# Will this change to a Trainium2 kernel pass its check?

The kernel runs 3 model parts in a row (cnx2, whispe, mpt1b) on the 8 cores of one Trainium2 chip. It is written with Tile and Bass and kept as a source tree under src/, which a build step joins into one file. The check builds it, runs it in the instruction-level simulator with the race detector on, and compares the outputs with a reference. The source before the change passes.

## The change

~~~diff
--- a/src/common/root.py
+++ b/src/common/root.py
@@ -2,6 +2,8 @@
 from concourse.replica_groups import get_cc_xor_peer_info
 from src.common.consts import BF
 PARTS = {"y0": (0, 4, (0, 64)), "y0B": (512, 2, (0, 32)), "y10": (0, 2, (0, 64)), "y11": (256, 2, (32, 96))}
+PLAN = {"land_y10": ("kt", 0, [128, 2, 1024], BF), "land_y11": ("kt", 4096, [128, 2, 1024], BF)}
+ARRIVALS = tuple(PLAN)
 def few(mask, n):
     bits = [1 << b for b in range(16) if mask >> b & 1][:n]
     assert len(bits) == n, (mask, n)
@@ -10,9 +12,8 @@
     def __init__(self, g):
         self.g = g
         self.bufs = {n: g.nc.dram_tensor(f"root_{n}", [128 * PARTS[n][1], 1024], BF) for n in ("y0", "y0B")}
-        self.land = {n: g.nc.dram_tensor(f"land_{n}", [128 * PARTS[n][1], 1024], BF, addr_space="Shared") for n in ("y10", "y11")}
     def arrivals(self):
-        return [b[:, :] for b in (*self.bufs.values(), *self.land.values())]
+        return [b[:, :] for b in self.bufs.values()]
     def collect(self, name, src, engines):
         cc, sem, buf, (_, tiles, starts) = self.g.ex.cc, self.g.ex.slot(), self.bufs[name], PARTS[name]
         places = buf[:, :].rearrange("(t r i) (h c) -> r h t i c", r=8, i=16, h=2)
@@ -25,14 +26,18 @@
                 cc.wait_inc(sem, 16 * engines, acquire=[buf[:, :]])
     def store(self, name, out):
         first, tiles, _ = PARTS[name]
+        for _ in self.only():
+            self.g.nc.sync.dma_start(out=out[first:first + 128 * tiles, :], in_=self.bufs[name][:, :])
+    def gather(self, name, src):
+        land, (_, tiles, starts) = self.g.t[f"land_{name}"], PARTS[name]
+        for h in range(2):
+            self.g.ex.gather(land[:, :, 512 * h:512 * h + 512], src[starts[h]:starts[h] + 16 * tiles, :], "R (t i) c -> S (R i) t c", sizes={"t": tiles}, final=True)
+    def only(self):
         for arm in self.g.tc.SwitchCoreId([mybir.EngineType.SP], n=128):
             if arm.logical % 8 == 0:
-                self.g.nc.sync.dma_start(out=out[first:first + 128 * tiles, :], in_=self.bufs[name][:, :])
-    def gather(self, name, src):
-        land, (_, tiles, starts) = self.land[name], PARTS[name]
-        for h in range(2):
-            self.g.ex.gather(land[:, 512 * h:512 * h + 512], src[starts[h]:starts[h] + 16 * tiles, :], "R (t i) c -> S (t R i) c", sizes={"t": tiles}, final=True, exact_deps=True)
+                yield
     def store_gathered(self, name, out):
         first, tiles, _ = PARTS[name]
-        self.g.nc.sync.dma_start(out=out[first:first + 128 * tiles, :], in_=self.land[name][:, :])
+        for _ in self.only():
+            self.g.nc.sync.dma_start(out=out[first:first + 128 * tiles, :].rearrange("(t p) c -> p t c", p=128), in_=self.g.t[f"land_{name}"][:])
 
--- a/src/main.py
+++ b/src/main.py
@@ -24,7 +24,7 @@
     with ExitStack() as stack:
         arena = Arena(nc, stack)
         t = {}
-        for plan in (consts.PLAN, plan1.PLAN, plan2.PLAN, plan3.PLAN):
+        for plan in (consts.PLAN, plan1.PLAN, plan2.PLAN, plan3.PLAN, root.PLAN):
             t.update(arena.place_all(plan))
         g = SimpleNamespace(
             nc=nc, tc=tc, ins=ins, outs=outs, t=t, banks=arena.banks, lanes=Lanes(tc), stream=Stream(tc),
@@ -32,7 +32,7 @@
         )
         g.root = root.Root(g)
         stack.enter_context(tc.manual_schedule())
-        arrivals = [t[n][:] for n in plan1.ARRIVALS + plan2.ARRIVALS + plan3.ARRIVALS] + g.root.arrivals()
+        arrivals = [t[n][:] for n in plan1.ARRIVALS + plan2.ARRIVALS + plan3.ARRIVALS + root.ARRIVALS] + g.root.arrivals()
         g.ex = Exchange(stack.enter_context(tc.collective(replica_groups=GROUPS, shared_outs=arrivals, sems=40)), nc)
         run(g)
 
--- a/src/mpt1b/mix.py
+++ b/src/mpt1b/mix.py
@@ -27,18 +27,15 @@
     m = dve.mark(nc.vector.tensor_tensor(t["vT3"][:], t["vT3"][:], b_d[:, :128], ALU.mult))
     s.done(m, t["vT3"], b_d)
     pe.wait(*m_p)
-def cache(g, s, b_m, part):
+def cache(g, s, b_m):
     t, L, nc = g.t, g.lanes, g.nc
     caches, pT = [t[f"V{c}"] for c in range(8)], t["pT3"]
-    for b in range(32 * part, 32 * part + 32):
+    for b in range(64):
         for q in range(2):
             m = nc.tensor.matmul(b_m[:, 2 * b:2 * b + 2], caches[b // PER][:, b % PER, q, :], pT[:, q, b, :], start=(q == 0), stop=(q == 1))
     m = L.pe.mark(m)
-    s.done(m, *caches[4 * part:4 * part + 4], pT, b_m)
-    return m
-def total(g, s, b_m, after):
-    t, L, nc = g.t, g.lanes, g.nc
-    L.dve.wait(after)
+    s.done(m, *caches, pT, b_m)
+    L.dve.wait(m)
     by_head = lambda a: a.rearrange("p (h b) -> p h b", h=2)
     m = L.dve.mark(nc.vector.tensor_tensor(by_head(t["mix3"][:]), by_head(t["vT3"][:]), b_m[:, :128].rearrange("p (b h) -> p h b", h=2), ALU.add))
     s.done(m, t["mix3"], t["vT3"], b_m)
--- a/src/mpt1b/out.py
+++ b/src/mpt1b/out.py
@@ -28,6 +28,7 @@
     s.done(m, t["y2"], t["ry2"], t["y1r"])
 def store(g):
     rows = g.outs[2][:, :].rearrange("s (r q c) -> q s r c", q=2, c=128)
-    for q in range(2):
-        g.nc.scalar.dma_start(out=rows[q], in_=g.t["y2"][64 * q:64 * q + 64, :, :])
+    for _ in g.root.only():
+        for q in range(2):
+            g.nc.sync.dma_start(out=rows[q], in_=g.t["y2"][64 * q:64 * q + 64, :, :])
 
--- a/src/schedule.py
+++ b/src/schedule.py
@@ -104,7 +104,6 @@
         a.value(s, 0, m_v)
         a.keep(s, 0)
     a.send_first()
-    g.root.collect("y0", t["y0"], 4)
     g.ex.known(*(t[n] for n in ("K3", "K4", "K5", "K6", "wqkv2", "wq3", "wo2a", "wo2b")))
     st.issue("load.w3", g.mlp2 + g.w3[1:2] + g.K[7:], sent=[t["mixA"]])
 def first_rows(g):
@@ -183,9 +182,7 @@
     with L.section("mpt1b.gap") as s:
         flip(g, s, 7, ring="late", dve_too=False)
         warm(g, s, 6, b[4], t["wdn2"])
-    st.issue("gate.y0", [], sent=[t["hsBa"]])
-    g.root.store("y0", g.outs[0])
-    st.issue("load.V", g.V + load3.out_weights(g))
+    st.issue("load.V", g.V + load3.out_weights(g), sent=[t["hsBa"]])
 def next_token(g):
     t, b, L = g.t, g.banks, g.lanes
     with L.section("mpt1b.queries") as s:
@@ -193,6 +190,7 @@
         m, _ = pair_norm(g, s, "_3", t["y1A"][:], t["z3"], t["y1A"], [m])
         m = qkv3.channels(g, s, b[1:3], [m])
         qkv3.queries(g, s, b[0], m)
+    g.root.collect("y0", t["y0"], 8)
     with L.section("mpt1b.scores") as s:
         m_v = fold3(g, s, "v")
         mlp.up(g, s, (b[4], b[5], b[7], b[3]))
@@ -202,28 +200,26 @@
         with L.section(f"whispe.down{c}") as s:
             mlp.down(g, s, c)
         mlp.send(g, c)
+    g.stream.issue("gate.y0", [], sent=[t["yp22"]])
+    for n in ("y0", "y0B"):
+        g.root.store(n, g.outs[0])
     g.ex.known(*(t[f"V{c}"] for c in range(8)))
     with L.section("mpt1b.mix") as s:
         mix3.weights(g, s, b[0], b[2], (*m, qkv3.values(g, s, b[1], m_v)))
-        mix3.cache(g, s, b[6], 0)
-    with L.section("whispe.total0") as s:
-        mlp.total(g, s, 0, b[4])
-    with L.section("mpt1b.mix2") as s:
-        mix3.total(g, s, b[6], mix3.cache(g, s, b[6], 1))
+        mix3.cache(g, s, b[6])
     mix3.send(g)
-    g.root.gather("y10", t["y10"])
 def end(g):
     t, b, L = g.t, g.banks, g.lanes
-    with L.section("whispe.total1") as s:
-        mlp.total(g, s, 1, b[4])
-    g.root.gather("y11", t["y11"])
+    for c in range(2):
+        with L.section(f"whispe.total{c}") as s:
+            mlp.total(g, s, c, b[4])
+        g.root.gather(f"y1{c}", t[f"y1{c}"])
     with L.section("mpt1b.project") as s:
         out3.residual(g, s, (b[1], b[3]))
         out3.project(g, s, b[0])
     out3.send(g)
     for c in range(2):
         g.root.store_gathered(f"y1{c}", g.outs[1])
-    g.root.store("y0B", g.outs[0])
     with L.section("mpt1b.finish") as s:
         out3.finish(g, s)
     out3.store(g)
~~~

## Review

The diff places land_y10 and land_y11 by root.PLAN in a region named "kt", at offsets 0 and 4096, where gathers formerly landed in DRAM. Which other plans place tiles in "kt"?

~~~text
$ grep -rnE '"kt"|class Arena|def place_all|def place\b|ARRIVALS|def only|SwitchCoreId' src
src/mpt1b/plan.py:6:    **{f"KT{c}": ("kt", 4096 * c, [128, PER, 2, 2, 64], BF) for c in range(CHUNKS)},
src/mpt1b/plan.py:18:ARRIVALS = ("rmix3", "ry2")
src/main.py:35:        arrivals = [t[n][:] for n in plan1.ARRIVALS + plan2.ARRIVALS + plan3.ARRIVALS] + g.root.arrivals()
src/cnx2/plan.py:20:ARRIVALS = (*(f"h1{c}" for c in range(OWN // ROWS)), "allp1", "yr10", "yr11", "yr12", "yr13")
src/common/arena.py:9:    ("kt", 32768),
src/common/arena.py:20:class Arena:
src/common/arena.py:26:    def place(self, name, region, at, shape, dtype):
src/common/arena.py:33:    def place_all(self, plan):
src/common/root.py:19:        for arm in self.g.tc.SwitchCoreId([mybir.EngineType.Pool], n=128):
src/common/root.py:28:        for arm in self.g.tc.SwitchCoreId([mybir.EngineType.SP], n=128):
src/whispe/plan.py:27:ARRIVALS = ("h2a", "h2b", "hma", "hmb", "yA", "rmixA", "rmix", "rypAa", "rypAb", "rsA", "yr20", "yr21", "yr22")
src/build.py:181:    def place(name):
~~~

Line 6 of src/mpt1b/plan.py answers: KT tiles start at 4096 times c in "kt", so land_y10 (2*1024*2 = 4096 bytes) lies on KT0 and land_y11 on KT1; that grep showed no other "kt" placement. From the diff's hunks in src/schedule.py: in what order do the last stages run, and which sections precede the gathers?

~~~text
$ cat -n src/schedule.py | sed -n '160,235p'
160	        a.keep(s, 5)
161	        a.value(s, 7)
162	        a.keep(s, 6)
163	        a.keep(s, 7)
164	    a.send()
165	def own_rows(g):
166	    t, b, st, L = g.t, g.banks, g.stream, g.lanes
167	    st.issue("load.wv", g.w3[2:], after=[t["rmix"]])
168	    with L.section("whispe.owned") as s:
169	        warm(g, s, 6, b[4], t["wdn2"])
170	        fold3(g, s, "k")
171	        mlp_first.owned(g, s, b[0])
172	    mlp_first.send_owned(g)
173	    with L.section("whispe.normB") as s:
174	        m = oproj(g, s, False, b[4])
175	        m, _ = pair_norm(g, s, "_B", b[4][:], t["zB"], b[4], [m], keep=t["x2B"])
176	        to_mlp = t["zB"], pair_blocks, (b[5], b[6]), [((t["hsBa"], t["hsBb"]), t["cols2"], config2.COL_GM, config2.COL_BM)], ([m], [m])
177	        to_channels(g, s, *to_mlp, chunks=(0,))
178	    with L.section("whispe.normB2") as s:
179	        to_channels(g, s, *to_mlp, chunks=(1,))
180	    for c in "ab":
181	        g.ex.gather(t["hm" + c][:], t["hsB" + c][:], "R p k c -> S p R k c")
182	    down1.send(g, 3)
183	    with L.section("mpt1b.gap") as s:
184	        flip(g, s, 7, ring="late", dve_too=False)
185	        warm(g, s, 6, b[4], t["wdn2"])
186	    st.issue("gate.y0", [], sent=[t["hsBa"]])
187	    g.root.store("y0", g.outs[0])
188	    st.issue("load.V", g.V + load3.out_weights(g))
189	def next_token(g):
190	    t, b, L = g.t, g.banks, g.lanes
191	    with L.section("mpt1b.queries") as s:
192	        m = mlp_first.total(g, s)
193	        m, _ = pair_norm(g, s, "_3", t["y1A"][:], t["z3"], t["y1A"], [m])
194	        m = qkv3.channels(g, s, b[1:3], [m])
195	        qkv3.queries(g, s, b[0], m)
196	    with L.section("mpt1b.scores") as s:
197	        m_v = fold3(g, s, "v")
198	        mlp.up(g, s, (b[4], b[5], b[7], b[3]))
199	        m = scores(g, s, b[1], b[2], lambda: merge(g, s, True, b[6]))
200	    g.root.collect("y0B", t["y0B"], 4)
201	    for c in range(3):
202	        with L.section(f"whispe.down{c}") as s:
203	            mlp.down(g, s, c)
204	        mlp.send(g, c)
205	    g.ex.known(*(t[f"V{c}"] for c in range(8)))
206	    with L.section("mpt1b.mix") as s:
207	        mix3.weights(g, s, b[0], b[2], (*m, qkv3.values(g, s, b[1], m_v)))
208	        mix3.cache(g, s, b[6], 0)
209	    with L.section("whispe.total0") as s:
210	        mlp.total(g, s, 0, b[4])
211	    with L.section("mpt1b.mix2") as s:
212	        mix3.total(g, s, b[6], mix3.cache(g, s, b[6], 1))
213	    mix3.send(g)
214	    g.root.gather("y10", t["y10"])
215	def end(g):
216	    t, b, L = g.t, g.banks, g.lanes
217	    with L.section("whispe.total1") as s:
218	        mlp.total(g, s, 1, b[4])
219	    g.root.gather("y11", t["y11"])
220	    with L.section("mpt1b.project") as s:
221	        out3.residual(g, s, (b[1], b[3]))
222	        out3.project(g, s, b[0])
223	    out3.send(g)
224	    for c in range(2):
225	        g.root.store_gathered(f"y1{c}", g.outs[1])
226	    g.root.store("y0B", g.outs[0])
227	    with L.section("mpt1b.finish") as s:
228	        out3.finish(g, s)
229	    out3.store(g)
~~~

Lines 195-219 of src/schedule.py show scores, down0-2 with sends, mix, total0, mpt1b.mix2 and mix3.send, then gather y10. Hazards so far: a remote landing over KT0/KT1, collect y0 reading later with 8 instead of 4, merged mix on b[6], and reordered SP waits. How do collect and few in src/common/root.py, named by the diff, count?

~~~text
$ cat -n src/common/root.py | sed -n '1,45p'
1	from concourse import mybir
2	from concourse.replica_groups import get_cc_xor_peer_info
3	from src.common.consts import BF
4	PARTS = {"y0": (0, 4, (0, 64)), "y0B": (512, 2, (0, 32)), "y10": (0, 2, (0, 64)), "y11": (256, 2, (32, 96))}
5	def few(mask, n):
6	    bits = [1 << b for b in range(16) if mask >> b & 1][:n]
7	    assert len(bits) == n, (mask, n)
8	    return sum(bits)
9	class Root:
10	    def __init__(self, g):
11	        self.g = g
12	        self.bufs = {n: g.nc.dram_tensor(f"root_{n}", [128 * PARTS[n][1], 1024], BF) for n in ("y0", "y0B")}
13	        self.land = {n: g.nc.dram_tensor(f"land_{n}", [128 * PARTS[n][1], 1024], BF, addr_space="Shared") for n in ("y10", "y11")}
14	    def arrivals(self):
15	        return [b[:, :] for b in (*self.bufs.values(), *self.land.values())]
16	    def collect(self, name, src, engines):
17	        cc, sem, buf, (_, tiles, starts) = self.g.ex.cc, self.g.ex.slot(), self.bufs[name], PARTS[name]
18	        places = buf[:, :].rearrange("(t r i) (h c) -> r h t i c", r=8, i=16, h=2)
19	        for arm in self.g.tc.SwitchCoreId([mybir.EngineType.Pool], n=128):
20	            rank = arm.logical % 8
21	            to = get_cc_xor_peer_info(arm.logical, rank, node_id_4=arm.node_id_4)
22	            for h in range(2):
23	                cc.remote_dma(places[rank, h], src[starts[h]:starts[h] + 16 * tiles, :], remote_sem=sem, pid=to.peer_pid, routing_id=to.peer_routing_id, dma_engine_mask=few(to.peer_dma_mask, engines))
24	            if rank == 0:
25	                cc.wait_inc(sem, 16 * engines, acquire=[buf[:, :]])
26	    def store(self, name, out):
27	        first, tiles, _ = PARTS[name]
28	        for arm in self.g.tc.SwitchCoreId([mybir.EngineType.SP], n=128):
29	            if arm.logical % 8 == 0:
30	                self.g.nc.sync.dma_start(out=out[first:first + 128 * tiles, :], in_=self.bufs[name][:, :])
31	    def gather(self, name, src):
32	        land, (_, tiles, starts) = self.land[name], PARTS[name]
33	        for h in range(2):
34	            self.g.ex.gather(land[:, 512 * h:512 * h + 512], src[starts[h]:starts[h] + 16 * tiles, :], "R (t i) c -> S (t R i) c", sizes={"t": tiles}, final=True, exact_deps=True)
35	    def store_gathered(self, name, out):
36	        first, tiles, _ = PARTS[name]
37	        self.g.nc.sync.dma_start(out=out[first:first + 128 * tiles, :], in_=self.land[name][:, :])
~~~

The diff's calls g.ex.gather, g.ex.slot, g.ex.known and g.stream.issue with sent= decide who waits and who increments; their owners are not yet known. Where are they defined, and which places name y0, y0B, y10, y11 and KT tiles?

~~~text
$ grep -rnE 'def (gather|slot|known|issue|send|send_first|total|wait|done|collect)\b|"y0B?"|"y1[01]"|f"y1\{|KT\{|g\.K\b|class (Exchange|Stream|Lanes)|"yp2[0-2]?|f"yp2|f"yr2' src
src/mpt1b/mix.py:39:def total(g, s, b_m, after):
src/mpt1b/mix.py:45:def send(g):
src/mpt1b/plan.py:6:    **{f"KT{c}": ("kt", 4096 * c, [128, PER, 2, 2, 64], BF) for c in range(CHUNKS)},
src/mpt1b/cache.py:6:    K, KT, n = t[f"K{c}"], t[f"KT{c}"], PER // 2
src/mpt1b/scores.py:8:    caches = [t[f"KT{c}"] for c in range(8)]
src/mpt1b/out.py:21:def send(g):
src/cnx2/down.py:13:def send(g, c):
src/cnx2/norm.py:27:def send(g):
src/cnx2/grn.py:21:def send(g):
src/cnx2/merge.py:15:        s.done(L.act.mark(nc.scalar.copy(t["y0B"][:], bank[:64, :])), bank, t["y0B"])
src/cnx2/plan.py:18:    "y0": ("s2", 0, [128, 512], BF), "y0B": ("s2", 1024, [64, 512], BF),
src/schedule.py:38:    g.K, g.V = load3.cache(g, "K"), load3.cache(g, "V")
src/schedule.py:52:    st.issue("load.K0", g.K[:4] + load2.qkv_weights(g), after=[t["h12"]])
src/schedule.py:59:    st.issue("load.wq", g.w3[:1] + g.K[4:6])
src/schedule.py:72:    st.issue("load.K6", g.K[6:7], sent=[t["yp11"]])
src/schedule.py:76:        m, _ = pair_norm(g, s, "_2", b[6][:], t["z2"], b[6], [m], keep=t["y0"])
src/schedule.py:86:        g.ex.gather(t["yA"][:, h, :], t["y0"][64 * h:64 * h + 16, :], "R i c -> S (R i) c")
src/schedule.py:107:    g.root.collect("y0", t["y0"], 4)
src/schedule.py:109:    st.issue("load.w3", g.mlp2 + g.w3[1:2] + g.K[7:], sent=[t["mixA"]])
src/schedule.py:187:    g.root.store("y0", g.outs[0])
src/schedule.py:200:    g.root.collect("y0B", t["y0B"], 4)
src/schedule.py:214:    g.root.gather("y10", t["y10"])
src/schedule.py:219:    g.root.gather("y11", t["y11"])
src/schedule.py:225:        g.root.store_gathered(f"y1{c}", g.outs[1])
src/schedule.py:226:    g.root.store("y0B", g.outs[0])
src/common/stream.py:4:class Stream:
src/common/stream.py:13:    def issue(self, name, loads, after=(), sent=(), queue=None):
src/common/order.py:9:    def wait(self, *marks):
src/common/order.py:29:    def done(self, mark, *tensors):
src/common/order.py:37:class Lanes:
src/common/root.py:4:PARTS = {"y0": (0, 4, (0, 64)), "y0B": (512, 2, (0, 32)), "y10": (0, 2, (0, 64)), "y11": (256, 2, (32, 96))}
src/common/root.py:12:        self.bufs = {n: g.nc.dram_tensor(f"root_{n}", [128 * PARTS[n][1], 1024], BF) for n in ("y0", "y0B")}
src/common/root.py:13:        self.land = {n: g.nc.dram_tensor(f"land_{n}", [128 * PARTS[n][1], 1024], BF, addr_space="Shared") for n in ("y10", "y11")}
src/common/root.py:16:    def collect(self, name, src, engines):
src/common/root.py:31:    def gather(self, name, src):
src/common/exchange.py:2:class Exchange:
src/common/exchange.py:5:    def known(self, *loads):
src/common/exchange.py:7:    def slot(self):
src/common/exchange.py:20:    def gather(self, dst, src, pattern, sizes=None, alone=False, final=False, **how):
src/whispe/mlp.py:28:        m = tile_sums(g, s, lambda k: t["hid2"][:, k, tile * 128:(tile + 1) * 128], t["wdn2"], g.rings["down2"], (t[f"yp2{c}"], n))
(51 lines in all)
~~~

Line 22-25 of src/common/root.py show two remote_dma on one slot semaphore per rank and a rank 0 wait of 16*engines; line 18 of src/cnx2/plan.py puts y0 at "s2" 0. Line 7 of src/common/exchange.py defines slot. How does the exchange hand out semaphores, and when are gathers waited for and ordered?

~~~text
$ cat -n src/common/exchange.py | sed -n '1,50p'
1	GROUPS = [list(range(8))]
2	class Exchange:
3	    def __init__(self, cc, nc):
4	        self.cc, self.nc, self.next, self.last = cc, nc, 0, []
5	    def known(self, *loads):
6	        self.nc.gpsimd.keepalive_nop([self.nc.gpsimd.lower_ap(t[:]) for t in loads])
7	    def slot(self):
8	        self.next += 1
9	        return self.cc.sems[self.next - 1]
10	    def _send(self, dst, src, alone=False, final=False, **how):
11	        sem = self.slot()
12	        if final:
13	            self.last.append((self.slot(), src))
14	            how["local_sem"] = self.last[-1][0]
15	        inc = self.cc.remote_dma_broadcast_einops(dst, src, remote_sem=sem, **how)
16	        self.cc.wait_inc(sem, inc, acquire=[dst], block_collective=alone)
17	    def finish(self):
18	        for sem, src in self.last:
19	            self.cc.wait_inc(sem, self.nc.gpsimd.remote_dma_broadcast_local_sem_inc, acquire_for_writing=[src], block_collective=True)
20	    def gather(self, dst, src, pattern, sizes=None, alone=False, final=False, **how):
21	        self._send(dst, src, alone, final, repeat=pattern, sizes=sizes, **how)
22	    def scatter(self, dst, src, pattern, sizes=None, alone=False):
23	        self._send(dst, src, alone, rearrange=pattern, sizes=sizes)
~~~

Line 16 of src/common/exchange.py shows each gather waiting on its own fresh slot, and lines 7-9 hand out each slot once, so counts do not mix. Which other tiles lie in "s2", and which lines read or write y0, KT tiles, y1 and land?

~~~text
$ grep -rnE '"s2"|"y0|"y1[012]?"|y1\{c|land_|KT\{|caches|f"K\{|"mix3"|"hsBa"|hidden_under' src
src/mpt1b/mix.py:32:    caches, pT = [t[f"V{c}"] for c in range(8)], t["pT3"]
src/mpt1b/mix.py:35:            m = nc.tensor.matmul(b_m[:, 2 * b:2 * b + 2], caches[b // PER][:, b % PER, q, :], pT[:, q, b, :], start=(q == 0), stop=(q == 1))
src/mpt1b/mix.py:37:    s.done(m, *caches[4 * part:4 * part + 4], pT, b_m)
src/mpt1b/mix.py:43:    m = L.dve.mark(nc.vector.tensor_tensor(by_head(t["mix3"][:]), by_head(t["vT3"][:]), b_m[:, :128].rearrange("p (b h) -> p h b", h=2), ALU.add))
src/mpt1b/mix.py:44:    s.done(m, t["mix3"], t["vT3"], b_m)
src/mpt1b/mix.py:46:    g.ex.gather(g.t["rmix3"][:], g.t["mix3"][:], "R p c -> S p R c")
src/mpt1b/plan.py:4:    **{f"K{c}": ("ks", 4096 * c, [128, PER, 2, 128], BF) for c in range(CHUNKS)},
src/mpt1b/plan.py:6:    **{f"KT{c}": ("kt", 4096 * c, [128, PER, 2, 2, 64], BF) for c in range(CHUNKS)},
src/mpt1b/plan.py:14:    "D3": ("wb", 800, [128, 128], BF), "mix3": ("wb", 1056, [128, 128], BF), "pT3": ("s1", 11584, [128, 2, 64, 2], BF),
src/mpt1b/cache.py:6:    K, KT, n = t[f"K{c}"], t[f"KT{c}"], PER // 2
src/mpt1b/scores.py:8:    caches = [t[f"KT{c}"] for c in range(8)]
src/mpt1b/scores.py:12:            m = nc.tensor.matmul(b_s[:, c:c + 1], caches[b // PER][:, b % PER, h, :, :].rearrange("p q s -> p (q s)"), t["qT3"][:, c:c + 1], start=True, stop=True)
src/mpt1b/scores.py:22:    s.done(m, *caches, t["qT3"], t["prod3"], t["ones32"], t["ident32"], S, b_s, b_t)
src/cnx2/merge.py:15:        s.done(L.act.mark(nc.scalar.copy(t["y0B"][:], bank[:64, :])), bank, t["y0B"])
src/cnx2/plan.py:18:    "y0": ("s2", 0, [128, 512], BF), "y0B": ("s2", 1024, [64, 512], BF),
src/schedule.py:76:        m, _ = pair_norm(g, s, "_2", b[6][:], t["z2"], b[6], [m], keep=t["y0"])
src/schedule.py:86:        g.ex.gather(t["yA"][:, h, :], t["y0"][64 * h:64 * h + 16, :], "R i c -> S (R i) c")
src/schedule.py:107:    g.root.collect("y0", t["y0"], 4)
src/schedule.py:176:        to_mlp = t["zB"], pair_blocks, (b[5], b[6]), [((t["hsBa"], t["hsBb"]), t["cols2"], config2.COL_GM, config2.COL_BM)], ([m], [m])
src/schedule.py:186:    st.issue("gate.y0", [], sent=[t["hsBa"]])
src/schedule.py:187:    g.root.store("y0", g.outs[0])
src/schedule.py:200:    g.root.collect("y0B", t["y0B"], 4)
src/schedule.py:214:    g.root.gather("y10", t["y10"])
src/schedule.py:219:    g.root.gather("y11", t["y11"])
src/schedule.py:225:        g.root.store_gathered(f"y1{c}", g.outs[1])
src/schedule.py:226:    g.root.store("y0B", g.outs[0])
src/common/arena.py:15:    ("s2", 23808),
src/common/root.py:4:PARTS = {"y0": (0, 4, (0, 64)), "y0B": (512, 2, (0, 32)), "y10": (0, 2, (0, 64)), "y11": (256, 2, (32, 96))}
src/common/root.py:12:        self.bufs = {n: g.nc.dram_tensor(f"root_{n}", [128 * PARTS[n][1], 1024], BF) for n in ("y0", "y0B")}
src/common/root.py:13:        self.land = {n: g.nc.dram_tensor(f"land_{n}", [128 * PARTS[n][1], 1024], BF, addr_space="Shared") for n in ("y10", "y11")}
src/whispe/plan.py:14:    "z2": ("s2", 2048, [128, 512], BF), "zA": ("s2", 3072, [128, 512], BF), "zB": ("s2", 2048, [128, 512], BF),
src/whispe/plan.py:15:    "hs2a": ("s2", 4096, [128, 4, 64], BF), "hs2b": ("s2", 4608, [128, 4, 64], BF),
src/whispe/plan.py:16:    "qT": ("s2", 5120, [128, 512], BF), "kT": ("s2", 6144, [128, 512], BF), "v2": ("s2", 7168, [128, 4, 128], BF),
src/whispe/plan.py:17:    **{f"Pw{i}": ("s2", at, [128, 512], BF) for i, at in enumerate((8192, 9216, 19072, 20096))},
src/whispe/plan.py:18:    "PT0": ("s2", 10240, [128, 4, 128], BF), "PT1": ("s2", 11264, [128, 4, 128], BF),
src/whispe/plan.py:19:    "mixA": ("s2", 12288, [128, 64], BF), "mixT": ("s2", 12416, [128, 8, 4, 16], BF), "x2A": ("s2", 13440, [128, 512], F32),
src/whispe/plan.py:20:    "hAa": ("s2", 15488, [128, 4, 64], BF), "hAb": ("s2", 16000, [128, 4, 64], BF), "hidA": ("s2", 16512, [128, 4, 64], BF),
src/whispe/plan.py:21:    "ypAa": ("s2", 17024, [128, 256], BF), "ypAb": ("s2", 17536, [128, 256], BF), "sA": ("s2", 3072, [16, 512], BF), "y1A": ("s2", 18048, [128, 512], BF),
src/whispe/plan.py:22:    "x2B": ("s2", 19072, [128, 512], F32), "hsBa": ("s2", 21120, [128, 4, 64], BF), "hsBb": ("s2", 21632, [128, 4, 64], BF),
src/whispe/plan.py:23:    "y10": ("s2", 22144, [128, 512], BF), "y11": ("s2", 2048, [128, 512], BF),
(43 lines in all)
~~~

Those 40 of 43 lines show y0 at "s2" 0 with no other "s2" tile below 1024 among them, and scores.py:8-22 as matmul readers of KT with s.done at 22; three lines stay unshown. Dropping exact_deps and landing in SBUF tiles depends on the library: what do exact_deps and the mask mean there?

~~~text
$ grep -rnE 'exact_deps|shared_outs|block_collective|peer_dma_mask|def (remote_dma|wait_inc|remote_dma_broadcast_einops)\b' lib/concourse
(library or docs, not printed)
~~~

The grep named declarations at lib/concourse/bass.py:811-844 without deciding exact_deps; the mask question stays open. Line 28 of src/whispe/mlp.py builds yp2 sums on which a remote KT overwrite depends. In src/whispe/mlp.py, what do down, send and total wait on, and how does b[4] serve total0 then total1?

~~~text
$ cat -n src/whispe/mlp.py | sed -n '1,60p'
1	from src.common.consts import ACT, ALU
2	from src.common.partials import add_terms, tile_sums
3	from src.common.warm import act_table
4	from src.whispe.config import CHUNKS, COL_UP, ROW_DOWN, tile_of
5	def up_term(g, m, kk, bank):
6	    t = g.t
7	    return g.nc.tensor.matmul(bank[:], t["wup2"][:, tile_of(kk), 128 * m:128 * m + 128], t["hm" + "ab"[kk // 4]][:, :, kk % 4, :], start=(kk == 0), stop=(kk == 7))
8	def up(g, s, banks):
9	    for m, bank in enumerate(banks):
10	        for kk in range(4):
11	            up_term(g, m, kk, bank)
12	    for m, bank in enumerate(banks):
13	        for kk in range(4, 8):
14	            mm = up_term(g, m, kk, bank)
15	        gelu(g, s, m, bank, g.lanes.pe.mark(mm))
16	    act_table(g, ACT.Exp)
17	def gelu(g, s, m, bank, mm):
18	    t, L, nc = g.t, g.lanes, g.nc
19	    s.done(mm, t["wup2"], t["hma"], t["hmb"], bank)
20	    L.act.wait(mm)
21	    out, src = t["hid2"][:, m, :].rearrange("p (m r i) -> p r m i", r=8, i=16), bank[:].rearrange("p (r m i) -> p r m i", r=8, i=16)
22	    m_a = L.act.mark(nc.scalar.activation(out, src, ACT.Gelu_apprx_tanh, bias=t["cols2"][:, COL_UP + m:COL_UP + m + 1]))
23	    s.done(m_a, t["hid2"], t["cols2"], bank)
24	def down(g, s, c, *after):
25	    t = g.t
26	    g.lanes.pe.wait(*after)
27	    for n, tile in enumerate(CHUNKS[c]):
28	        m = tile_sums(g, s, lambda k: t["hid2"][:, k, tile * 128:(tile + 1) * 128], t["wdn2"], g.rings["down2"], (t[f"yp2{c}"], n))
29	    s.done(m, t["hid2"], t["wdn2"])
30	def send(g, c):
31	    t = g.t
32	    g.ex.scatter(t[f"yr2{c}"][:], t[f"yp2{c}"][:], "R (S i) t c -> S (R i) t c", sizes={"i": 16})
33	def total(g, s, half, bank):
34	    t, L, nc = g.t, g.lanes, g.nc
35	    rows = slice(32 * half, 32 * half + 32)
36	    places = [slice(64 * h + 32 * half, 64 * h + 32 * half + 32) for h in range(2)]
37	    bias = (lambda h: t["pick"][:, ROW_DOWN, :32], lambda h, cols: t["brows"][:, cols])
38	    if half == 0:
39	        add_terms(g, s, bank, [slice(64 * h + 32, 64 * h + 64) for h in range(2)], [bias], [t["pick"], t["brows"]])
40	    terms, arrived = [bias], []
41	    for c in ((0,), (1, 2))[half]:
42	        arrived.append(t[f"yr2{c}"])
43	        for n, tile in enumerate(CHUNKS[c]):
44	            terms.append((lambda h, k=tile: t["sel"][:, k, rows], lambda h, cols, a=arrived[-1], n=n: a[:, n, cols]))
45	    L.dve.wait(add_terms(g, s, bank, places, terms, [t["pick"], t["brows"], t["sel"], *arrived]))
46	    s.done(L.dve.mark(nc.vector.tensor_tensor(t[f"y1{half}"][:], bank[:], t["x2B"][:], ALU.add)), t[f"y1{half}"], t["x2B"], bank)
~~~

Lines 24-46 of src/whispe/mlp.py show scatter of yp2 to yr2, and total of yr20 for half 0; the add_terms to b[4] carries no wait on total0's DVE read. Line 9 of src/common/order.py defines wait and line 29 done. Do these create the waits, or does something else track b[4]?

~~~text
$ cat -n src/common/order.py | sed -n '1,62p'
1	from contextlib import contextmanager
2	class Lane:
3	    def __init__(self, tc, engine, name):
4	        self.engine, self.sem, self.n, self.base = engine, tc.alloc_semaphore(name), 0, 0
5	    def mark(self, inst):
6	        inst.then_inc(self.sem, 1)
7	        self.n += 1
8	        return self, self.n
9	    def wait(self, *marks):
10	        need = {}
11	        for lane, n in marks:
12	            need[lane] = max(n, need.get(lane, 0))
13	        for lane, n in need.items():
14	            if n > lane.base:
15	                self.engine.wait_ge(lane.sem, n - lane.base)
16	class Ring:
17	    def __init__(self, *slots):
18	        self.slots, self.credits, self.n = slots, [()] * len(slots), 0
19	    def take(self, lane):
20	        at = self.n % len(self.slots)
21	        self.n += 1
22	        lane.wait(*self.credits[at])
23	        return at, self.slots[at]
24	    def give(self, at, *marks):
25	        self.credits[at] = marks
26	class Section:
27	    def __init__(self, settled):
28	        self.table, self.tail, self.settled, self.read = {}, [], settled, {}
29	    def done(self, mark, *tensors):
30	        lane, n = mark
31	        self.read.update({id(t): t for t in tensors if id(t) in self.settled})
32	        tensors = [t for t in tensors if id(t) not in self.settled]
33	        if tensors:
34	            self.table.setdefault((lane.sem, n - lane.base), []).extend(t[:] for t in tensors)
35	    def last(self, lane, *tensors):
36	        self.tail.append((lane, tensors))
37	class Lanes:
38	    def __init__(self, tc):
39	        nc = tc.nc
40	        self.tc = tc
41	        self.pe, self.act, self.dve, self.pool = (
42	            Lane(tc, e, n) for e, n in ((nc.tensor, "pe"), (nc.scalar, "act"), (nc.vector, "dve"), (nc.gpsimd, "pool")))
43	        self.all = (self.pe, self.act, self.dve, self.pool)
44	        self.settled = set()
45	    def settle(self, *tensors):
46	        self.settled |= {id(t) for t in tensors}
47	    @contextmanager
48	    def section(self, name):
49	        s = Section(self.settled)
50	        with self.tc.tile_critical(name=name, done=s.table):
51	            yield s
52	            for lane, tensors in s.tail:
53	                s.done((lane, lane.n), *tensors)
54	            used = [lane for lane in self.all if lane.n > lane.base]
55	            for lane in used:
56	                s.table.setdefault((lane.sem, lane.n - lane.base), [])
57	            s.table.setdefault((used[0].sem, 1), []).extend(t[:] for t in s.read.values())
58	        for lane in self.all:
59	            lane.base = lane.n
~~~

Lines 10-15 and 50-59 of src/common/order.py show that waits are explicit inside a tile_critical section, and marks of earlier sections emit none because n must exceed lane.base; the section boundary carries b[4]. The diff merges two mix sections, so do weights, cache and total in src/mpt1b/mix.py order pT3, vT3 and b[6] among themselves?

~~~text
$ cat -n src/mpt1b/mix.py | sed -n '1,47p'
1	from src.common.consts import ALU, BF
2	from src.mpt1b.config import PER
3	def clear_weights(g, s):
4	    s.done(g.lanes.pool.mark(g.nc.gpsimd.memset(g.t["pT3"][:], 0.0)), g.t["pT3"])
5	def weights(g, s, b_p, b_d, after):
6	    t, L, nc = g.t, g.lanes, g.nc
7	    pe, act, dve, pool = L.all
8	    pT = t["pT3"]
9	    ps = b_p[:].bitcast(BF)
10	    pe.wait(after[0])
11	    for q in range(2):
12	        for h in range(2):
13	            hp = slice(64 * h, 64 * h + 64)
14	            m = nc.tensor.transpose(ps[hp, 64 * q:64 * q + 64], t["P3"][hp, 64 * q:64 * q + 64], t["ident"][hp, hp])
15	    m = pe.mark(m)
16	    s.done(m, t["P3"], t["ident"], b_p)
17	    m_p = []
18	    for h, (lane, copy) in enumerate(((dve, nc.vector.tensor_copy), (act, nc.scalar.copy))):
19	        hp = slice(64 * h, 64 * h + 64)
20	        lane.wait(m)
21	        m_p.append(lane.mark(copy(pT[hp, :, :, h], ps[hp, :128].rearrange("p (q b) -> p q b", q=2))))
22	        s.done(m_p[h], pT, b_p)
23	    pe.wait(after[1])
24	    m = pe.mark(nc.tensor.matmul(b_d[:, :128], t["ones"][:], t["D3"][:], start=True, stop=True))
25	    s.done(m, t["ones"], t["D3"], b_d)
26	    dve.wait(m, after[2])
27	    m = dve.mark(nc.vector.tensor_tensor(t["vT3"][:], t["vT3"][:], b_d[:, :128], ALU.mult))
28	    s.done(m, t["vT3"], b_d)
29	    pe.wait(*m_p)
30	def cache(g, s, b_m, part):
31	    t, L, nc = g.t, g.lanes, g.nc
32	    caches, pT = [t[f"V{c}"] for c in range(8)], t["pT3"]
33	    for b in range(32 * part, 32 * part + 32):
34	        for q in range(2):
35	            m = nc.tensor.matmul(b_m[:, 2 * b:2 * b + 2], caches[b // PER][:, b % PER, q, :], pT[:, q, b, :], start=(q == 0), stop=(q == 1))
36	    m = L.pe.mark(m)
37	    s.done(m, *caches[4 * part:4 * part + 4], pT, b_m)
38	    return m
39	def total(g, s, b_m, after):
40	    t, L, nc = g.t, g.lanes, g.nc
41	    L.dve.wait(after)
42	    by_head = lambda a: a.rearrange("p (h b) -> p h b", h=2)
43	    m = L.dve.mark(nc.vector.tensor_tensor(by_head(t["mix3"][:]), by_head(t["vT3"][:]), b_m[:, :128].rearrange("p (b h) -> p h b", h=2), ALU.add))
44	    s.done(m, t["mix3"], t["vT3"], b_m)
45	def send(g):
46	    g.ex.gather(g.t["rmix3"][:], g.t["mix3"][:], "R p c -> S p R c")
~~~

In src/mpt1b/mix.py pT3 and b[6] are covered by lines 29 and 41, but vT3 is written by DVE at 27 and read by DVE at 43; line 41's PE mark does not wait on 27. That hazard is new in one section. Do existing DVE steps in src/cnx2 read their own results without waiting on the DVE mark?

~~~text
$ grep -rnE 'dve\.(wait|mark)|nc\.vector|act\.wait|pool\.wait|nc\.gpsimd\.' src/cnx2
src/cnx2/norm.py:9:    dve.wait(after[0])
src/cnx2/norm.py:10:    nc.vector.bn_stats(st[:, 0, :], b[1][:OWN, :])
src/cnx2/norm.py:11:    dve.wait(after[1])
src/cnx2/norm.py:12:    dve.wait(dve.mark(nc.vector.bn_stats(st[:, 1, :], b[2][:OWN, :])))
src/cnx2/norm.py:13:    dve.wait(dve.mark(nc.vector.bn_aggr(mv[:, :], st[:, :, :])))
src/cnx2/norm.py:14:    m = dve.mark(nc.vector.tensor_scalar(rs[:], mv[:, 1:2], EPS_NORM, None, ALU.add))
src/cnx2/norm.py:15:    dve.wait(inverse_root(g, s, rs, rs[:], m))
src/cnx2/norm.py:16:    act.wait(dve.mark(nc.vector.scalar_tensor_tensor(nm[:, :], mv[:, 0:1], -1.0, rs[:, :], ALU.mult, ALU.mult)))
src/cnx2/norm.py:17:    m_0 = dve.mark(nc.vector.tensor_scalar(z[:, :512], b[1][:OWN, :], mv[:, 0:1], rs[:, 0:1], ALU.subtract, ALU.mult))
src/cnx2/grn.py:8:    dve.wait(after)
src/cnx2/grn.py:9:    pool.wait(dve.mark(nc.vector.reduce_sum(tot[:], sq[:].rearrange("p (c m) -> p m c", m=4), axis=AX.X)))
src/cnx2/grn.py:10:    m = pool.mark(nc.gpsimd.tensor_tensor(size[:], tot[:], t["power"][:, 1:2].to_broadcast([128, 4]), ALU.pow))
src/cnx2/grn.py:12:    dve.wait(m)
src/cnx2/grn.py:13:    m = dve.mark(nc.vector.tensor_scalar(tot[:], size[:], EPS_GRN, 0.0, ALU.add, ALU.add, accum_out=part[:]))
src/cnx2/grn.py:18:    dve.wait(m)
src/cnx2/grn.py:19:    s.done(dve.mark(nc.vector.tensor_copy(t["mine1"][:], bank[0:1, 0:1])), t["mine1"], bank)
src/cnx2/grn.py:20:    s.done(dve.mark(nc.vector.tensor_mul(t["gs1"][:], size[:], t["cols2"][:, COL_GRN1:COL_GRN1 + 4])), size, t["gs1"], t["cols2"])
src/cnx2/grn.py:29:    dve.wait(m)
src/cnx2/grn.py:30:    dve.wait(dve.mark(nc.vector.reciprocal(inv[:], bank[:, 0:1])))
src/cnx2/grn.py:31:    m = dve.mark(nc.vector.tensor_scalar(sc[:], t["gs1"][:], inv[:, 0:1], 1.0, ALU.mult, ALU.add))
src/cnx2/grn.py:33:    dve.wait(m)
src/cnx2/grn.py:34:    act.wait(m)
src/cnx2/grn.py:39:            k_d = dve.mark(nc.vector.tensor_scalar_mul(hid[:, m, :], hid[:, m, :], sc[:, m:m + 1]))
src/cnx2/merge.py:14:        L.act.wait(m)
src/cnx2/conv.py:11:            marks[0] = L.dve.mark(nc.vector.tensor_scalar_mul(out, t["ident"][:], tap))
src/cnx2/conv.py:15:            marks[2] = L.pool.mark(nc.gpsimd.tensor_scalar_mul(out, t["ident"][:], tap))
src/cnx2/conv.py:26:    pe.wait(dve.mark(nc.vector.tensor_copy(t["move"][:, :], t["move32"][:, :])))
src/cnx2/conv.py:28:    for half, (bank, lane, copy) in enumerate(((b[0], act, nc.scalar.copy), (b[6], dve, nc.vector.tensor_copy))):
src/cnx2/fold.py:4:        nc.vector.tensor_mul(t["wdn1"][:, m, :], t["wdn1"][:, m, :], t["ls1"][:])
src/cnx2/fold.py:5:    m = L.dve.mark(nc.vector.tensor_mul(t["brows"][0:1, :], t["brows"][0:1, :], t["ls1"][0:1, :]))
src/cnx2/up.py:16:            act.wait(pe.mark(mm))
src/cnx2/up.py:20:            dve.wait(m_a, (dve, dve.n))
src/cnx2/up.py:21:            m_q = dve.mark(nc.vector.scalar_tensor_tensor(t["junk1"][:].rearrange("p (r i) -> p r i", i=ROWS), o, 1.0, o, ALU.mult, ALU.mult, accum_out=sq[:, c * 4 + m:c * 4 + m + 1]))
~~~

They do not: src/cnx2/norm.py lines 12-13 and src/cnx2/up.py line 20 make DVE wait on DVE's own marks before a dependent operation, which the merged section lacks for vT3. Do the docs say whether the race detector accepts two dependent operations on one engine without a semaphore wait?

~~~text
$ grep -rnE 'same engine|same-engine|own engine|in program order|in-order|RAW|race detector' docs
(library or docs, not printed)
~~~

The docs grep pointed to docs/trainium-docs/engines/02-vector-engine.md:325, which reports, measured on trn2 in the default relaxed ordering mode, stale reads in two cases where a DVE op read what the DVE op directly before it had written and no semaphore lay between; line 333 describes a held instruction as one that waits at its start until all earlier Vector instructions are done; whether the detector counts line 43 as held stays unread. Does the run report the vT3 pair of src/mpt1b/mix.py?

## Verdict

1. The change lands y10/y11 in "kt", delays collect y0 with 8 engines, moves stores to SP and merges mpt1b.mix with mpt1b.mix2.
2. Landing: land_y10 and land_y11 cover KT0 and KT1. Their readers are scores.py:12 matmuls. down0 (mlp.py:24-29) follows on PE, its yp20 is scattered (30-32), and total0 needs yr20 (41-45) before y10 is sent. Remote overwriting is therefore likely ordered; the library's handling was not read.
3. y0: "s2" 0-1024 showed no other tile in the 40 of 43 lines printed. Each slot is fresh (exchange.py:7-9). The count is 8 ranks * 2 transfers * engines = 16*engines if each engine adds one. Whether each mask has 8 bits (root.py:5-8) stays open, as do the SP gate and the outputs of other cores.
4. b[6] and pT3: mix.py:29 and 41 cover them.
5. vT3: DVE writes it at mix.py:27 and reads it at 43. Before, a section boundary lay between, and s.done at 28 gave Tile the write. Now both lie in one tile_critical, where order.py:9-15 emits just explicit waits. Line 41 waits for the PE mark; PE waited on m_p (29), marked before line 27. Nothing waits for the mark of 27.
6. norm.py:12-13 and up.py:20 wait on DVE's own marks, and line 325 of that docs page warns of an unwaited read by the DVE op directly after the write, in the default relaxed ordering mode. This weighs most: likely a data race on vT3, unless the detector treats line 43 as held.

Forecast: data race.

## The check

~~~text
tile_stack_cnx2_whispe_mpt1b.py: 40 modules, 1410 lines
E   concourse.bass_interp.WorkerRaceCondition: Worker process crashed during simulation: 1 (exit code 1), 2 (exit code 1), 3 (exit code 1), 4 (exit code 1), 5 (exit code 1), 6 (exit code 1), 7 (exit code 1), 8 (exit code 1)
E   Worker 1 raised bass_rust.RaceCondition: Single-core race (core 0)
E   READ(timed_kernel/vT3_262) without proper synchronization with prior op WRITE(timed_kernel/vT3_262) which is DVE instruction #228, but this READ is only synchronized with DVE instructions through #227.
E   Prior Instruction I-3055 : DVE TensorTensor wait:S[pe]>=113 out=[dt.float32@timed_kernel/vT3_262_set:[[128, 128], [1, 128]]] in=[dt.float32@timed_kernel/vT3_262_set:[[128, 128], [1, 128]], dt.float32@bank2_set:[[512, 128], [1, 128]]] op=AluOpType.mult  update:S[dve]++1 layer=timed_kernel
E   Current Instruction I-3187 : DVE TensorTensor wait:S[collective_18_88]>=16 out=[dt.bfloat16@timed_kernel/mix3_267_set:[[128, 128], [1, 128]]] in=[dt.float32@timed_kernel/vT3_262_set:[[128, 128], [1, 128]], dt.float32@bank6_set:[[512, 128], [1, 2], [2, 64]]] op=AluOpType.add  update:S[dve]++1 layer=timed_kernel
E   Prior WRITE AP: PhysicalAccessPattern(ap=[[128, 128], [1, 128]], offset=0, dtype=dt.float32, dynamic_ap_info=None, memref='timed_kernel/vT3_262', memsetref='timed_kernel/vT3_262_set', shape_register=None, bass_ap=None)
E   Current READ AP: PhysicalAccessPattern(ap=[[128, 128], [1, 128]], offset=0, dtype=dt.float32, dynamic_ap_info=None, memref='timed_kernel/vT3_262', memsetref='timed_kernel/vT3_262_set', shape_register=None, bass_ap=None)
E   Shadow view of prior WRITE:2008
E   Shadow view of current READ:2008
E   Prior Instruction Traceback:
E     File "test_sim_stack_cnx2_whispe_mpt1b.py", line 1161, in test_tile_stack_cnx2_whispe_mpt1b
E       _rtest()
E     File "test_sim_stack_cnx2_whispe_mpt1b.py", line 867, in test_tile_stack_cnx2_whispe_mpt1b
E       _ret = tile_stack_cnx2_whispe_mpt1b_kernel(tc, ins, outs)
E     File "src/main.py:37, in tile_stack_cnx2_whispe_mpt1b_kernel
E       schedule__run(g)
E     File "src/schedule.py:28, in schedule__run
E       schedule__next_token(g)
E     File "src/schedule.py:208, in schedule__next_token
E       mpt1b_mix__weights(g, s, b[0], b[2], (*m, mpt1b_qkv__values(g, s, b[1], m_v)))
E     File "src/mpt1b/mix.py:27, in mpt1b_mix__weights
E       m = dve.mark(nc.vector.tensor_tensor(t["vT3"][:], t["vT3"][:], b_d[:, :128], common_consts__ALU.mult))
E   Current Instruction Traceback:
E     File "test_sim_stack_cnx2_whispe_mpt1b.py", line 1161, in test_tile_stack_cnx2_whispe_mpt1b
E       _rtest()
E     File "test_sim_stack_cnx2_whispe_mpt1b.py", line 867, in test_tile_stack_cnx2_whispe_mpt1b
E       _ret = tile_stack_cnx2_whispe_mpt1b_kernel(tc, ins, outs)
E     File "src/main.py:37, in tile_stack_cnx2_whispe_mpt1b_kernel
E       schedule__run(g)
E     File "src/schedule.py:28, in schedule__run
E       schedule__next_token(g)
E     File "src/schedule.py:209, in schedule__next_token
E       mpt1b_mix__cache(g, s, b[6])
E     File "src/mpt1b/mix.py:40, in mpt1b_mix__cache
E       m = L.dve.mark(nc.vector.tensor_tensor(by_head(t["mix3"][:]), by_head(t["vT3"][:]), b_m[:, :128].rearrange("p (b h) -> p h b", h=2), common_consts__ALU.add))
E   caused by RuntimeError: in instruction I-3187: OpDebugInfo(OpDebugInfoData { op_name: None, tensorizer_id: None, filename: Some("tile_stack_cnx2_whispe_mpt1b.py"), lineno: Some(825), bass_funcname: Some("mpt1b_mix__cache"), kernel_name: Some("test_tile_stack_cnx2_whispe_mpt1b:timed_kernel"), 
E   (The other workers' errors are in this exception's `raised`, and on stderr.)
1 failed
~~~

## Finding the cause

The run answered that the vT3 pair does race. Does a wait on DVE's own latest mark before line 40, in the form of src/cnx2/up.py:20, let the merged section pass?

The message names a single-core race on vT3: the DVE multiply at src/mpt1b/mix.py:27 (DVE instruction #228) writes it, and the DVE add at line 40 reads it while synchronized with DVE through #227. The change folded total into cache and the mpt1b.mix2 section into mpt1b.mix. Before, s.done at line 28 handed the write to the section boundary, so Tile ordered the later read. Now both operations lie in one tile_critical section, where src/common/order.py:9-15 emits the explicit waits. The wait before line 40 is on the last PE mark alone; PE waited on m_p at line 29, and those marks are made at line 21, before the multiply. Nothing therefore orders the multiply's write before the add's read.

~~~diff
--- a/src/mpt1b/mix.py
+++ b/src/mpt1b/mix.py
@@ -35,7 +35,7 @@
             m = nc.tensor.matmul(b_m[:, 2 * b:2 * b + 2], caches[b // PER][:, b % PER, q, :], pT[:, q, b, :], start=(q == 0), stop=(q == 1))
     m = L.pe.mark(m)
     s.done(m, *caches, pT, b_m)
-    L.dve.wait(m)
+    L.dve.wait(m, (L.dve, L.dve.n))
     by_head = lambda a: a.rearrange("p (h b) -> p h b", h=2)
     m = L.dve.mark(nc.vector.tensor_tensor(by_head(t["mix3"][:]), by_head(t["vT3"][:]), b_m[:, :128].rearrange("p (b h) -> p h b", h=2), ALU.add))
     s.done(m, t["mix3"], t["vT3"], b_m)
~~~

The race on vT3 should go away, because line 40 then waits for the DVE mark of line 27 as well as the PE mark. The kernel likely passes; the landing over KT0 and KT1 and the root-only outputs were not reached by the check before and remain the residual risk.

~~~text
tile_stack_cnx2_whispe_mpt1b.py: 40 modules, 1410 lines
Relative error of output 0 in the simulator: 2.859e-03
Relative error of output 1 in the simulator: 4.538e-03
Relative error of output 2 in the simulator: 5.964e-03
1 passed
~~~

## Why

The change folded total into cache in src/mpt1b/mix.py and dropped the section mpt1b.mix2, so the DVE multiply that writes vT3 (line 27) and the DVE add that reads it (line 40) came to lie in one section. The add's explicit wait named the last PE mark; PE had waited on m_p, marked at line 21, before the multiply. The run reported RaceCondition on vT3: the write is DVE instruction #228, the read was synchronized through #227. Adding (L.dve, L.dve.n) to that wait was the sole edit, and the kernel then passed, which isolates the missing wait. Here the vT3 write and read held with a section boundary between them, as in the source before, or with a wait on DVE's latest mark inside one section, and raced there with the PE wait alone.

Read before the verdict: src/schedule.py:160-235, src/common/root.py:1-45, src/common/exchange.py:1-50, src/whispe/mlp.py:1-60, src/common/order.py:1-62, src/mpt1b/mix.py:1-47.
